# Will this change to a Trainium2 kernel pass its check?

The kernel runs 3 model parts in a row (internlm, longf, tinymoe) on the 8 cores of one Trainium2 chip. It is written with Tile and Bass and kept as a source tree under src/, which a build step joins into one file. The check builds it, runs it in the instruction-level simulator with the race detector on, and compares the outputs with a reference. The source before the change passes.

## The change

~~~diff
--- a/src/common/stream.py
+++ b/src/common/stream.py
@@ -8,7 +8,7 @@
     src: Any
     queue: str = "sync"
 class Stream:
-    def __init__(self, tc, marks, ring=12, soft=3):
+    def __init__(self, tc, marks, ring=12, soft=6):
         self.tc, self.nc, self.marks, self.count = tc, tc.nc, marks, 0
         self.hard = cycle([tc.alloc_semaphore(f"stream_{n}") for n in range(ring)])
         self.soft = cycle([tc.alloc_semaphore(f"soft_{n}") for n in range(soft)])
--- a/src/internlm/output.py
+++ b/src/internlm/output.py
@@ -13,7 +13,7 @@
 def own_first(plan):
     return plan.y_far[:, TILES * FAR_COLUMNS :]
 def project_near(k, link, plan, i):
-    out = project_columns(k, k.outputs, plan, i, plan.w_near, plan.x_near[:, i, :])
+    out = project_columns(k, k.outputs if i else k.lone, plan, i, plan.w_near, plan.x_near[:, i, :])
     if i == 0:
         copy(k.nc, "act", own_first(plan), out[:])
         return
@@ -21,7 +21,7 @@
     copy(k.nc, "dve", y[:], out[:])
     link.gather(plan.y_near[i][:], y[:], "R t c -> S t R c")
 def project_far(k, plan, i):
-    out = project_columns(k, k.far, plan, i, plan.w_far, plan.x_far[:, i, :])
+    out = project_columns(k, k.far if i else k.lone, plan, i, plan.w_far, plan.x_far[:, i, :])
     copy(k.nc, "act", own_far(plan, i), out[:])
 def send_far(link, plan):
     plan.landed = link.to_first([plan.far[:, :, :]], [(lambda rank: plan.far[rank, :, :], plan.y_far[:])])
--- a/src/longf/plan.py
+++ b/src/longf/plan.py
@@ -1,5 +1,5 @@
 from src.common.arena import D
-from src.common.memory import BIASES, EARLY, GATHERED, LATE, PARTS, WEIGHTS2, WORK, WORK_END, X_OWN, Y_ALL
+from src.common.memory import BIASES, EARLY, FIRST, GATHERED, LATE, PARTS, WEIGHTS2, WORK, WORK_END, X_OWN
 from src.common.types import BF16, CORES, F32, P
 from src.longf.config import HALF, HEADS, HIDDEN_STEPS, NEAR, NEAR_OWN, NEAR_TILES, OWN, QKV, ROWS, STEPS, TILES, TOKENS, WIDTH
 class Plan:
@@ -47,7 +47,7 @@
         s = k.area(WORK_END - 1760, WORK_END - 160)
         self.scratch = s.ring("scratch2", [P, 24], F32, 2, "crit2-ffn2")
     def _own(self, k):
-        s = k.area(X_OWN, Y_ALL)
+        s = k.area(FIRST, BIASES)
         self.midT = s.take("mid2T", [P, STEPS, OWN], BF16, "ffn2")
         s = k.area(WEIGHTS2, WEIGHTS2 + 4608)
         self.hidden = s.take("hidden2", [P, HIDDEN_STEPS, TOKENS], BF16, "ffn2-out")
@@ -58,6 +58,6 @@
         s = k.area(GATHERED + 12_288, GATHERED + 20_480)
         self.midT_all = s.take("mid2T_all", [P, CORES, STEPS, OWN], BF16, "attn2-ffn2")
         self.x_own = s.take("x2_own", [P, HALF], BF16, "attn2-ffn2")
-        s = k.area(PARTS, BIASES)
+        s = k.area(PARTS, FIRST)
         self.parts = [s.take("parts2", [P, TILES // 2, WIDTH], BF16, "ffn2") for _ in range(TILES // 2)]
 
--- a/src/score.py
+++ b/src/score.py
@@ -90,18 +90,18 @@
     near_attend(0), mix(4), near_attend(1), near(0), warm(2), near_attend(2), near_attend(3),
     flip_rows(), weigh2(0), mark(2), load_small(), load_lift(0, 1, after=2), load_lift(1, after=2), q(0, 0), q(0, 1), raise_query(), near_out(4),
     near(1), far_out(3), near(2), far_out(2), near(3), near(4), near(5), near(6),
-    turn_query(), weigh2(1), flip2(3), project2(3),
-    merge_gains(), near(7), near(8), mark_sent(3), load_lower(0, after=3), load_lift(2), flip_heads2(3), far_out(4), flip_query(), load_own(),
-    score(0), begin_weights(0),
+    turn_query(), merge_gains(), wake(12),
+    near(7), wake(12), near(8), mark_sent(3), flip2(3), project2(3), load_lower(0, after=3), load_lift(2), weigh2(1), flip_heads2(3), far_out(4),
+    flip_query(), load_own(), score(0), begin_weights(0),
 )
 TINYMOE = (
     flip3(), keep3(), far_out(1), end_weights(0), links(1), flip_weights2(0), mix2(0), weigh2(2), flip_weights2(1), lift(0, 0), mix2(1),
     lift(0, 1), flip_weights2(2), weigh2(3), mix2(2), flip_weights(0), lift(0, 2), lift(0, 3), flip_weights2(3), mix2(3), own(0), mix(0),
     load_lower(1), load_lift(3),
     load_lower(2), lift(1, 0), scales(), lift(1, 1), lift(1, 2), factors(), gate(0), lift(1, 3), gate(1),
-    spread_norm(0), spread_norm(1), far_out(0), near_out(0), send_far(), lower(0), lift(2, 0), lift(2, 1), own(1), lift(2, 2), lift(2, 3), own(2),
+    spread_norm(0), spread_norm(1), lower(0), lift(2, 0), lift(2, 1), own(1), lift(2, 2), lift(2, 3), own(2),
     mark_sent(6), load_lift(4, after=6), load_lower(3), load_lower(4), gate(2), lower(1), expert(3), own_lift(0), own_lift(1), own_lift(2),
-    own_lower(0), own_lower(1), own(3), own_lower(2), own_lower(3), own(4),
+    own_lower(0), own_lower(1), own(3), own_lower(2), own_lower(3), own(4), far_out(0), near_out(0), send_far(),
     store_near(1, 2, 3, 4), store_far(), expert(4), lower(4), finish(0), own(5), own(6), finish(1), finish(2),
 )
 
~~~

## Review

The change moves mid2T to the area FIRST to BIASES, ends the area of parts2 at FIRST, doubles the soft semaphores, uses k.lone in two projections, and reorders the score. Where are FIRST, BIASES, PARTS, X_OWN, Y_ALL and the pool lone defined and used in src?

~~~text
$ grep -rnE '\b(FIRST|BIASES|PARTS|X_OWN|Y_ALL)\b|\blone\b|\bsoft\b' src
src/internlm/plan.py:2:from src.common.memory import FIRST, GATHERED, WORK, WORK_END, X_OWN, Y_ALL
src/internlm/plan.py:16:        self.first_xT = a.sbuf("first_xT", [P, STEPS, P], BF16, FIRST, "attn1-attn2")
src/internlm/plan.py:22:        s = k.area(X_OWN, Y_ALL)
src/internlm/plan.py:26:            i: a.sbuf("y_near", [P, CORES, NEAR_COLUMNS], BF16, Y_ALL + 1536 * (i - 1), "load-attn2") for i in tiles if i
src/internlm/plan.py:28:        self.y_far = a.sbuf("y_far", [P, PACK], BF16, Y_ALL + 6144, "load-attn2")
src/common/stream.py:11:    def __init__(self, tc, marks, ring=12, soft=3):
src/common/stream.py:14:        self.soft = cycle([tc.alloc_semaphore(f"soft_{n}") for n in range(soft)])
src/common/stream.py:17:            group = [(next(self.soft if load.queue == "gpsimd" else self.hard), load) for load in group]
src/common/memory.py:4:X_OWN = WEIGHTS2 + 23_040
src/common/memory.py:5:Y_ALL = X_OWN + 2560
src/common/memory.py:6:PARTS = Y_ALL + 8192
src/common/memory.py:7:FIRST = PARTS + 6144
src/common/memory.py:8:BIASES = FIRST + 4096
src/common/memory.py:9:WORK = BIASES + 1792
src/common/program.py:26:        self.lone = Banks(self.arena, [0])
src/longf/plan.py:2:from src.common.memory import BIASES, EARLY, GATHERED, LATE, PARTS, WEIGHTS2, WORK, WORK_END, X_OWN, Y_ALL
src/longf/plan.py:8:        s = k.area(WEIGHTS2, X_OWN)
src/longf/plan.py:13:        s = k.area(BIASES, WORK)
src/longf/plan.py:50:        s = k.area(X_OWN, Y_ALL)
src/longf/plan.py:61:        s = k.area(PARTS, BIASES)
src/longf/own.py:25:    out = k.lone.take("out2", [P, HALF], F32)
src/longf/own.py:34:    bank = k.lone.take("flip", [P, BLOCKS, P], BF16)
src/longf/own.py:62:    bank = k.lone.take("rows", [P, HALF], F32)
~~~

FIRST is PARTS + 6144, BIASES is FIRST + 4096, first_xT lies at FIRST with lifetime attn1-attn2 (internlm/plan.py:16), and k.lone is Banks on bank 0. Is mid2T or parts2 able to share bytes with first_xT while it is live, and what else does longf/plan.py place there and over which phases?

~~~text
$ cat -n src/longf/plan.py | sed -n '1,64p'
1	from src.common.arena import D
2	from src.common.memory import BIASES, EARLY, GATHERED, LATE, PARTS, WEIGHTS2, WORK, WORK_END, X_OWN, Y_ALL
3	from src.common.types import BF16, CORES, F32, P
4	from src.longf.config import HALF, HEADS, HIDDEN_STEPS, NEAR, NEAR_OWN, NEAR_TILES, OWN, QKV, ROWS, STEPS, TILES, TOKENS, WIDTH
5	class Plan:
6	    def __init__(self, k):
7	        a = k.arena
8	        s = k.area(WEIGHTS2, X_OWN)
9	        self.w_qkv = s.take("w2_qkv", [P, STEPS, QKV], BF16, "load-attn2")
10	        self.w_o = s.take("w2_o", [P, STEPS, WIDTH], BF16, "load-ffn2")
11	        self.w_up = s.take("w2_up", [P, STEPS, HIDDEN_STEPS * P], BF16, "load-ffn2")
12	        self.w_down = s.take("w2_down", [P, HIDDEN_STEPS, WIDTH], BF16, "load-ffn2")
13	        s = k.area(BIASES, WORK)
14	        self.rows = s.take("rows", [ROWS, WIDTH], BF16, "load-ffn2")
15	        self.b_up = s.take("b_up", [HIDDEN_STEPS, P], BF16, "load-ffn2")
16	        self._attention(k)
17	        self._near(k)
18	        self._own(k)
19	    def _attention(self, k):
20	        s = k.area(EARLY, LATE)
21	        self.weights = s.ring("weights2", [P, 3, P], BF16, 4, "attn2-crit2")
22	        self.weightsT = s.ring("weights2T", [P, 3, P], BF16, 4, "attn2-crit2")
23	        self.small = s.ring("small2", [P, 4, HEADS], F32, 4, "attn2-crit2")
24	        self.qkv = s.take("qkv2", [P, TILES, QKV], BF16, "attn2-crit2")
25	        self.qkT = s.take("qk2T", [P, 2, TOKENS], BF16, "attn2-crit2")
26	        s = k.area(WORK, WORK_END - 1760)
27	        self.mix = s.take("mix2", [P, TOKENS], BF16, "attn2-ffn2")
28	        self.mix_all = s.take("mix2_all", [P, CORES, OWN], BF16, "attn2-ffn2")
29	        self.scored, self.weighted, self.flipped = {}, {}, {}
30	    def _near(self, k):
31	        s = k.area(LATE, LATE + 24_576)
32	        self.xT = s.ring("x2T", [P, STEPS, P], BF16, 2, "attn2-crit2")
33	        self.near_wide = s.ring("near_wide", [NEAR, WIDTH], BF16, 1, "crit2")
34	        self.near_mix = s.take("near_mix", [P, NEAR], BF16, "attn2-crit2")
35	        self.near_mix_all = s.take("near_mix_all", [P, CORES, NEAR], BF16, "attn2-crit2")
36	        self.near_mask = s.take("near_mask", [NEAR, NEAR_TILES * P], BF16, "attn2-crit2")
37	        self.picks = [s.take("pick", [P, NEAR], BF16, "attn2-crit2") for _ in range(2)]
38	        self.near_hidden = s.take("near_hidden", [P, HIDDEN_STEPS, NEAR], BF16, "crit2")
39	        self.near_midT = s.take("near_midT", [P, STEPS, NEAR], BF16, "crit2")
40	        self.near_parts = s.take("near_parts", [NEAR, WIDTH], BF16, "attn2-crit2")
41	        self.near_rows = s.take("near_rows", [NEAR_OWN, WIDTH], BF16, "crit2")
42	        self.near_out_rows = s.take("near_out_rows", [NEAR, WIDTH], BF16, "attn2-crit2")
43	        s = k.area(D + 1536, D + 3520)
44	        self.near_owners = s.take("near_owners", [NEAR, NEAR_OWN], BF16, "attn2-out")
45	        self.norms = s.take("norms", [P, 2, HALF], BF16, "attn2-ffn2")
46	        self.params = s.take("params", [P, 2 * STEPS + 1, 8], F32, "attn2-ffn2")
47	        s = k.area(WORK_END - 1760, WORK_END - 160)
48	        self.scratch = s.ring("scratch2", [P, 24], F32, 2, "crit2-ffn2")
49	    def _own(self, k):
50	        s = k.area(X_OWN, Y_ALL)
51	        self.midT = s.take("mid2T", [P, STEPS, OWN], BF16, "ffn2")
52	        s = k.area(WEIGHTS2, WEIGHTS2 + 4608)
53	        self.hidden = s.take("hidden2", [P, HIDDEN_STEPS, TOKENS], BF16, "ffn2-out")
54	        self.wide = s.take("wide2", [P, HALF], BF16, "ffn2-out")
55	        self.y = s.take("y2", [P, HALF], BF16, "ffn2-out")
56	        s = k.area(WEIGHTS2 + 4608, WEIGHTS2 + 13_824)
57	        self.part = s.take("part2", [P, TILES, WIDTH], BF16, "moe")
58	        s = k.area(GATHERED + 12_288, GATHERED + 20_480)
59	        self.midT_all = s.take("mid2T_all", [P, CORES, STEPS, OWN], BF16, "attn2-ffn2")
60	        self.x_own = s.take("x2_own", [P, HALF], BF16, "attn2-ffn2")
61	        s = k.area(PARTS, BIASES)
62	        self.parts = [s.take("parts2", [P, TILES // 2, WIDTH], BF16, "ffn2") for _ in range(TILES // 2)]
~~~

The longf plan places mid2T and parts2 with lifetime ffn2 and hidden2 with ffn2-out; the tile sizes need constants. What are WIDTH, TILES, STEPS, OWN, HALF and the other constants of longf, and which lines read mid2T and parts2?

~~~text
$ grep -rnE '^[A-Z_0-9, ]+ = |first_xT|\.midT\b|\.midT_all|\.parts\b|y_far\b|y_near\b|\.lone|\.outputs\b|k\.far\b' src/longf
src/longf/params.py:3:BLOCKS = 2 * STEPS + 1
src/longf/tokens.py:6:    return before.y_near[FIRST_TILE + j][:].rearrange("t r c -> t (r c)")
src/longf/config.py:1:TOKENS = 512
src/longf/config.py:2:WIDTH = 768
src/longf/config.py:3:TILES = TOKENS // 128
src/longf/config.py:4:HEAD = 64
src/longf/config.py:5:HEADS = 2
src/longf/config.py:6:WORKERS = 6
src/longf/config.py:7:STEPS = WIDTH // 128
src/longf/config.py:8:QKV = 3 * HEADS * HEAD
src/longf/config.py:9:HIDDEN = 3072
src/longf/config.py:10:HIDDEN_STEPS = HIDDEN // 8 // 128
src/longf/config.py:11:OWN = TOKENS // 8
src/longf/config.py:12:ROWS_A_TILE = OWN // TILES
src/longf/config.py:13:HALF = WIDTH // 2
src/longf/config.py:14:SCALE = 0.125
src/longf/config.py:15:EPS = 1e-5
src/longf/config.py:16:WINDOW = 128
src/longf/config.py:17:FIRST_TILE = 1
src/longf/config.py:18:NEAR = 96
src/longf/config.py:19:NEAR_TILES = 3
src/longf/config.py:20:NEAR_OWN = NEAR // 8
src/longf/config.py:21:NORMS = ("g_a", "b_a", "g_m", "b_m")
src/longf/config.py:22:ROW_QKV, ROW_O, ROW_DOWN, ROW_NORMS = 0, 1, 2, 3
src/longf/config.py:23:ROWS = ROW_NORMS + len(NORMS)
src/longf/near.py:10:HALVES = (slice(0, HALF), slice(HALF, WIDTH))
src/longf/plan.py:51:        self.midT = s.take("mid2T", [P, STEPS, OWN], BF16, "ffn2")
src/longf/plan.py:59:        self.midT_all = s.take("mid2T_all", [P, CORES, STEPS, OWN], BF16, "attn2-ffn2")
src/longf/plan.py:62:        self.parts = [s.take("parts2", [P, TILES // 2, WIDTH], BF16, "ffn2") for _ in range(TILES // 2)]
src/longf/own.py:22:BLOCKS = HALF // P
src/longf/own.py:23:LAST = ("g_m", "b_m")
src/longf/own.py:25:    out = k.lone.take("out2", [P, HALF], F32)
src/longf/own.py:34:    bank = k.lone.take("flip", [P, BLOCKS, P], BF16)
src/longf/own.py:39:        scale_and_shift(k.nc, ("dve", "act")[h], plan.midT[:, s, :], bank[:, b, h * OWN : (h + 1) * OWN], gain, bias)
src/longf/own.py:40:    link.gather(plan.midT_all[:], plan.midT[:], "R p s t -> S p R s t")
src/longf/own.py:49:    chain(k.nc, bank[:], [(plan.w_up[:, s, f * P : (f + 1) * P], plan.midT_all[:, :, s, :]) for s in range(STEPS)])
src/longf/own.py:60:    link.scatter(plan.parts[n][:], plan.part[:, tiles, :], "R (S t) j c -> S (R t) j c", t=ROWS_A_TILE)
src/longf/own.py:62:    bank = k.lone.take("rows", [P, HALF], F32)
src/longf/own.py:66:            pair = (plan.midT[:, h * BLOCKS + b, :], k.consts.ident[:])
src/longf/own.py:68:        parts = [(k.consts.owners(j), plan.parts[j // 2][:, j % 2, columns]) for j in range(TILES)]
(44 lines in all)
~~~

parts2 takes 2 tiles of 2*768*2 = 3072 bytes, 6144 in all, which is exactly FIRST minus PARTS, and mid2T takes 6*64*2 = 768 bytes of the 4096 after FIRST. Hazards so far: mid2T on first_xT bytes, first use of bank 0, soft counts, order of engines. Which other area or sbuf calls could lie on those bytes?

~~~text
$ grep -rnE '\.area\(|\.sbuf\(|Banks\(|WEIGHTS2|PHASES|WORK_END' src
src/tinymoe/plan.py:2:from src.common.memory import GATHERED, WORK, WORK_END
src/tinymoe/plan.py:18:            self.gate.append(a.sbuf("gate", [P, STEPS, HIDDEN], BF16, lift, lift_life))
src/tinymoe/plan.py:19:            self.up.append(a.sbuf("up", [P, STEPS, HIDDEN], BF16, lift + MATRIX, lift_life))
src/tinymoe/plan.py:20:            self.down.append(a.sbuf("down", [P, HIDDEN_STEPS, WIDTH], BF16, lower, lower_life))
src/tinymoe/plan.py:21:        s = k.area(WORK + 2048, WORK_END - 1760)
src/tinymoe/plan.py:28:        d = k.area(D + 3520, GATHERED)
src/tinymoe/plan.py:35:        self.hidden = k.area(D, D + 1536).ring("hidden3", [P, HIDDEN_STEPS, TOKENS], BF16, 2, "moe-moe2")
src/tinymoe/plan.py:36:        s = k.area(WORK_END - 160, WORK_END)
src/tinymoe/plan.py:40:        s = k.area(GATHERED + 4096, GATHERED + 12_288)
src/tinymoe/plan.py:43:        self.part = a.sbuf("part3", [TOKENS, WIDTH], BF16, C, "moe2-out")
src/internlm/plan.py:2:from src.common.memory import FIRST, GATHERED, WORK, WORK_END, X_OWN, Y_ALL
src/internlm/plan.py:9:        self.x = [a.sbuf("x", [P, WIDTH], BF16, C + 4096 * i, "load-attn1") for i in tiles]
src/internlm/plan.py:10:        s, self.w = k.area(C + 20_480, C + 36_864), [[None] * len(WEIGHTS) for _ in range(CHUNKS)]
src/internlm/plan.py:16:        self.first_xT = a.sbuf("first_xT", [P, STEPS, P], BF16, FIRST, "attn1-attn2")
src/internlm/plan.py:17:        self.mix_all = [a.sbuf("mix_all", [P, CORES, QUERIES, P], BF16, GATHERED + 4096 * i, "load-proj1") for i in tiles]
src/internlm/plan.py:18:        s = k.area(D + 28_672, D + 36_864)
src/internlm/plan.py:22:        s = k.area(X_OWN, Y_ALL)
src/internlm/plan.py:26:            i: a.sbuf("y_near", [P, CORES, NEAR_COLUMNS], BF16, Y_ALL + 1536 * (i - 1), "load-attn2") for i in tiles if i
src/internlm/plan.py:28:        self.y_far = a.sbuf("y_far", [P, PACK], BF16, Y_ALL + 6144, "load-attn2")
src/internlm/plan.py:32:        self.gain = a.sbuf("gain", [P, WIDTH], BF16, B + 25_600, "load-attn1")
src/internlm/plan.py:33:        self.gain_row = a.sbuf("gain_row", [1, WIDTH], BF16, B + 29_696, "load")
src/internlm/plan.py:34:        s = k.area(WORK, WORK_END)
src/common/arena.py:8:PHASES = ("load", "attn1", "proj1", "attn2", "crit2", "ffn2", "moe", "moe2", "out")
src/common/arena.py:21:        first, last = (PHASES.index(x) for x in (life.split("-") * 2)[:2])
src/common/arena.py:46:        return self.arena.sbuf(name, shape, dtype, self._room(name, shape, dtype), life)
src/common/memory.py:3:WEIGHTS2 = CONSTANTS_END
src/common/memory.py:4:X_OWN = WEIGHTS2 + 23_040
src/common/memory.py:10:WORK_END = END
src/common/program.py:13:        self.flips = Banks(self.arena, [0, 1])
src/common/program.py:14:        self.spread = Banks(self.arena, [2, 3, 4, 5])
src/common/program.py:15:        self.pairs = Banks(self.arena, [2, 3])
src/common/program.py:16:        self.wide = Banks(self.arena, [2, 3, 4, 5], width=2)
src/common/program.py:17:        self.turns = Banks(self.arena, [5, 4])
src/common/program.py:18:        self.mixes = Banks(self.arena, [5])
src/common/program.py:19:        self.heads = Banks(self.arena, [6, 7])
src/common/program.py:20:        self.outputs = Banks(self.arena, [7])
src/common/program.py:21:        self.far = Banks(self.arena, [6, 7])
src/common/program.py:22:        self.near = Banks(self.arena, [2, 3])
src/common/program.py:23:        self.scores = Banks(self.arena, [4, 5, 0, 1, 4, 5, 4, 5, 4, 5])
src/common/program.py:24:        self.sums = Banks(self.arena, [6, 7])
(56 lines in all)
~~~

program.py:26 builds k.lone as Banks on bank 0. Which banks do the other pools hold?

~~~text
$ cat -n src/common/program.py | sed -n '1,80p'
1	from src.common.arena import END, SMALL, Area, Arena, Banks
2	from src.common.consts import Consts
3	from src.common.order import Marks
4	from src.common.stream import Stream
5	CONSTANTS_END = SMALL + 1312
6	class Program:
7	    def __init__(self, tc, ins, outs, stack):
8	        self.tc, self.nc, self.ins, self.outs = tc, tc.nc, ins, outs
9	        self.arena = Arena(tc, stack)
10	        self.consts = Consts(self.nc, Area(self.arena, SMALL, CONSTANTS_END))
11	        self.marks = Marks(tc)
12	        self.stream = Stream(tc, self.marks)
13	        self.flips = Banks(self.arena, [0, 1])
14	        self.spread = Banks(self.arena, [2, 3, 4, 5])
15	        self.pairs = Banks(self.arena, [2, 3])
16	        self.wide = Banks(self.arena, [2, 3, 4, 5], width=2)
17	        self.turns = Banks(self.arena, [5, 4])
18	        self.mixes = Banks(self.arena, [5])
19	        self.heads = Banks(self.arena, [6, 7])
20	        self.outputs = Banks(self.arena, [7])
21	        self.far = Banks(self.arena, [6, 7])
22	        self.near = Banks(self.arena, [2, 3])
23	        self.scores = Banks(self.arena, [4, 5, 0, 1, 4, 5, 4, 5, 4, 5])
24	        self.sums = Banks(self.arena, [6, 7])
25	        self.lifts = Banks(self.arena, [2, 3, 4, 5])
26	        self.lone = Banks(self.arena, [0])
27	        self.own = Banks(self.arena, [0, 4, 5])
28	    def area(self, start=CONSTANTS_END, end=END):
29	        return Area(self.arena, start, end)
~~~

In the old score far_out(0), near_out(0) and send_far stood before lower(0); now they follow own(4), with own(5) and own(6) after store_far. Which own steps take bank 0 from k.lone, and does any keep a bank 0 tile open from own(4) to own(5)?

~~~text
$ cat -n src/longf/own.py | sed -n '1,80p'
1	from src.common.evac import copy
2	from src.common.norms import scale_and_shift, standardize_pairs
3	from src.common.pe import chain, cut, flip
4	from src.common.types import ALU, BF16, CORES, F32, FN, P
5	from src.longf.config import (
6	    EPS,
7	    HALF,
8	    HIDDEN_STEPS,
9	    NORMS,
10	    OWN,
11	    ROW_DOWN,
12	    ROW_NORMS,
13	    ROW_O,
14	    ROWS,
15	    ROWS_A_TILE,
16	    STEPS,
17	    TILES,
18	    TOKENS,
19	    WORKERS,
20	)
21	from src.longf.params import norm_of, up_bias
22	BLOCKS = HALF // P
23	LAST = ("g_m", "b_m")
24	def project(k, plan):
25	    out = k.lone.take("out2", [P, HALF], F32)
26	    k.nc.tensor.matmul(out[:], lhsT=k.consts.ident[:], rhs=plan.x_own[:], start=True, stop=False, skip_group_check=True)
27	    pairs = [(k.consts.row(ROW_O, ROWS, OWN), plan.rows[:]), *((plan.mix_all[:, r, :], plan.w_o[:, r, :]) for r in range(WORKERS))]
28	    for n, (lhsT, w) in enumerate(pairs):
29	        for h in range(2):
30	            columns, last = w[:, h * HALF : (h + 1) * HALF], n == len(pairs) - 1
31	            k.nc.tensor.matmul(out[h * OWN : (h + 1) * OWN, :], lhsT=lhsT, rhs=columns, start=False, stop=last, skip_group_check=True)
32	    standardize_pairs(k.nc, plan.wide[:], out[:], EPS, plan.scratch.take(), k.consts.half[:])
33	def gather_mid(k, link, plan):
34	    bank = k.lone.take("flip", [P, BLOCKS, P], BF16)
35	    flip(k.nc, bank, cut(plan.wide[:]), k.consts.ident)
36	    for s in range(STEPS):
37	        h, b = divmod(s, BLOCKS)
38	        gain, bias = norm_of(plan, "a", s)
39	        scale_and_shift(k.nc, ("dve", "act")[h], plan.midT[:, s, :], bank[:, b, h * OWN : (h + 1) * OWN], gain, bias)
40	    link.gather(plan.midT_all[:], plan.midT[:], "R p s t -> S p R s t")
41	def spread_norm(k, plan, n):
42	    out = k.sums.take("spread", [P, HALF], F32)
43	    for h in range(2):
44	        row = k.consts.row(ROW_NORMS + NORMS.index(LAST[n]), ROWS, OWN)
45	        chain(k.nc, out[h * OWN : (h + 1) * OWN, :], [(row, plan.rows[:, h * HALF : (h + 1) * HALF])])
46	    copy(k.nc, "act", plan.norms[:, n, :], out[:])
47	def lift(k, plan, f):
48	    bank = k.own.take("hidden2", [P, TOKENS], F32)
49	    chain(k.nc, bank[:], [(plan.w_up[:, s, f * P : (f + 1) * P], plan.midT_all[:, :, s, :]) for s in range(STEPS)])
50	    out = plan.hidden[:, f, :].rearrange("p (j r t) -> p r j t", j=TILES, r=CORES)
51	    tokens = bank[:].rearrange("p (r j t) -> p r j t", j=TILES, r=CORES)
52	    k.nc.scalar.activation(out, tokens, FN.Gelu_apprx_tanh, bias=up_bias(plan, f))
53	def lower(k, plan, j, h):
54	    bank = k.own.take("down2", [P, HALF], F32)
55	    tokens, columns = slice(j * P, (j + 1) * P), slice(h * HALF, (h + 1) * HALF)
56	    chain(k.nc, bank[:], [(plan.hidden[:, f, tokens], plan.w_down[:, f, columns]) for f in range(HIDDEN_STEPS)])
57	    copy(k.nc, ("act", "dve")[h], plan.part[:, j, columns], bank[:])
58	def scatter_parts(link, plan, n):
59	    tiles = slice(2 * n, 2 * n + 2)
60	    link.scatter(plan.parts[n][:], plan.part[:, tiles, :], "R (S t) j c -> S (R t) j c", t=ROWS_A_TILE)
61	def finish(k, plan):
62	    bank = k.lone.take("rows", [P, HALF], F32)
63	    for h in range(2):
64	        rows, columns = bank[h * OWN : (h + 1) * OWN, :], slice(h * HALF, (h + 1) * HALF)
65	        for b in range(BLOCKS):
66	            pair = (plan.midT[:, h * BLOCKS + b, :], k.consts.ident[:])
67	            k.nc.tensor.matmul(rows[:, b * P : (b + 1) * P], lhsT=pair[0], rhs=pair[1], start=b == 0, stop=False, skip_group_check=True)
68	        parts = [(k.consts.owners(j), plan.parts[j // 2][:, j % 2, columns]) for j in range(TILES)]
69	        pairs = [(k.consts.row(ROW_DOWN, ROWS, OWN), plan.rows[:, columns]), *parts]
70	        for n, (lhsT, rhs) in enumerate(pairs):
71	            k.nc.tensor.matmul(rows, lhsT=lhsT, rhs=rhs, start=False, stop=n == len(pairs) - 1, skip_group_check=True)
72	    standardize_pairs(k.nc, plan.wide[:], bank[:], EPS, plan.scratch.take(), k.consts.half[:])
73	    for out, op, n in ((plan.wide, ALU.mult, 0), (plan.y, ALU.add, 1)):
74	        k.nc.vector.tensor_tensor(out[:], plan.wide[:], plan.norms[:, n, :], op)
75	def send(link, plan):
76	    y = plan.y[:].rearrange("p (s t) -> p s t", s=STEPS)
77	    plan.landed = link.to_first([plan.midT_all[:]], [(lambda rank: plan.midT_all[:, rank], y)])
78	def store_output(k, plan):
79	    tiles = k.outs[1][:, :].rearrange("(j r t) (h c) -> h j t r c", j=TILES, t=ROWS_A_TILE, h=2)
80	    for h, queue in enumerate((k.nc.scalar, k.nc.sync)):
~~~

own.py shows k.lone tiles out2, flip and rows. The output steps use plan tiles of the first model. Where do first_xT, x_near, x_far, w_near, w_far, far and y_far lie, and until which phase?

~~~text
$ cat -n src/internlm/plan.py | sed -n '1,60p'
1	from src.common.arena import A, B, C, D, Ring
2	from src.common.memory import FIRST, GATHERED, WORK, WORK_END, X_OWN, Y_ALL
3	from src.common.types import BF16, CORES, F32, P
4	from src.internlm.config import ANGLE_PARTS, CHUNKS, FAR_COLUMNS, HEAD, NEAR_COLUMNS, PACK, QUERIES, STEPS, TILES, TURNED, WEIGHTS, WIDTH
5	class Plan:
6	    def __init__(self, k):
7	        a = k.arena
8	        tiles = range(TILES)
9	        self.x = [a.sbuf("x", [P, WIDTH], BF16, C + 4096 * i, "load-attn1") for i in tiles]
10	        s, self.w = k.area(C + 20_480, C + 36_864), [[None] * len(WEIGHTS) for _ in range(CHUNKS)]
11	        for w in (1, 2, 0):
12	            for c in range(CHUNKS):
13	                name, width = WEIGHTS[w]
14	                self.w[c][w] = s.take(name, [P, STEPS // CHUNKS, width], BF16, "load-attn1" if w else "load-attn2")
15	        self.xT = Ring(a, "xT", [P, STEPS, P], BF16, D, 2, "attn1")
16	        self.first_xT = a.sbuf("first_xT", [P, STEPS, P], BF16, FIRST, "attn1-attn2")
17	        self.mix_all = [a.sbuf("mix_all", [P, CORES, QUERIES, P], BF16, GATHERED + 4096 * i, "load-proj1") for i in tiles]
18	        s = k.area(D + 28_672, D + 36_864)
19	        self.w_near = s.take("w_near", [P, CORES, QUERIES, NEAR_COLUMNS], BF16, "load-proj1")
20	        self.w_far = s.take("w_far", [P, CORES, QUERIES, FAR_COLUMNS], BF16, "load-proj1")
21	        self.y = Ring(a, "y", [P, NEAR_COLUMNS], BF16, B + 24_576, 3, "proj1-attn2")
22	        s = k.area(X_OWN, Y_ALL)
23	        self.x_near = s.take("x_near", [P, TILES, NEAR_COLUMNS], BF16, "load-proj1")
24	        self.x_far = s.take("x_far", [P, TILES, FAR_COLUMNS], BF16, "load-proj1")
25	        self.y_near = {
26	            i: a.sbuf("y_near", [P, CORES, NEAR_COLUMNS], BF16, Y_ALL + 1536 * (i - 1), "load-attn2") for i in tiles if i
27	        }
28	        self.y_far = a.sbuf("y_far", [P, PACK], BF16, Y_ALL + 6144, "load-attn2")
29	        self.far = k.nc.dram_tensor("far", [CORES, P, PACK], BF16)
30	        self.junk = Ring(a, "junk", [P, WIDTH], BF16, A + 24_576, 1, "load-attn1")
31	        self.xg = Ring(a, "xg", [P, WIDTH], BF16, A + 28_672, 2, "load-attn1")
32	        self.gain = a.sbuf("gain", [P, WIDTH], BF16, B + 25_600, "load-attn1")
33	        self.gain_row = a.sbuf("gain_row", [1, WIDTH], BF16, B + 29_696, "load")
34	        s = k.area(WORK, WORK_END)
35	        self.angles = [
36	            [s.take(name, [P, len(part), HEAD // 2], BF16, "load-attn1") for name in ("cos", "sin")] for part in ANGLE_PARTS
37	        ]
38	        self.root = s.take("root", [P, TILES], F32, "load-attn1")
39	        self.mean_square = s.take("mean_square", [P, TILES], F32, "load-attn1")
40	        self.squares = s.take("squares", [P, 2], F32, "load-attn1")
41	        self.raw = s.ring("raw", [P, TURNED, HEAD], BF16, 1, "attn1")
42	        self.qk = s.ring("qk", [P, TURNED, HEAD], BF16, 1, "attn1")
43	        self.part = s.ring("part", [P, 2, TURNED, HEAD], BF16, 1, "attn1")
44	        self.qkT = s.take("qkT", [P, TILES, TURNED, P], BF16, "attn1")
45	        self.v = s.take("v", [P, TILES, HEAD], BF16, "attn1")
46	        self.weights = s.ring("weights", [P, TILES, P], BF16, 2, "attn1")
47	        self.weightsT = s.ring("weightsT", [P, TILES, QUERIES, P], BF16, 1, "attn1")
48	        self.small = s.ring("small", [P, 4, QUERIES], F32, 4, "attn1")
49	        self.mix = s.ring("mix", [P, QUERIES, P], BF16, 3, "attn1")
50	        self.scaled, self.flipped, self.projected, self.raws, self.heads = {}, {}, {}, {}, {}
51	        self.scores, self.scored, self.weighted = {}, {}, {}
52	    def angles_of(self, i):
53	        part = next(n for n, tiles in enumerate(ANGLE_PARTS) if i in tiles)
54	        return [t[:, i - ANGLE_PARTS[part][0], :] for t in self.angles[part]]
~~~

mix_all[0] lies at GATHERED, w_near at D + 28672, all marked load-proj1, and x_near at X_OWN. What does the tinymoe plan place over those bytes, and in which phases?

~~~text
$ cat -n src/tinymoe/plan.py | sed -n '1,60p'
1	from src.common.arena import A, B, C, D
2	from src.common.memory import GATHERED, WORK, WORK_END
3	from src.common.types import BF16, F32, P
4	from src.tinymoe.config import EXPERTS, HIDDEN, HIDDEN_STEPS, SOURCE_WIDTH, STEPS, TOKENS, WIDTH
5	MATRIX = 12_288
6	PLACES = (
7	    (A, "attn1-moe", A + 2 * MATRIX, "attn2-moe"),
8	    (B, "load-moe", B + 2 * MATRIX, "crit2-moe"),
9	    (C + MATRIX, "ffn2-moe", C, "moe"),
10	    (A, "moe2", A + 2 * MATRIX, "moe2"),
11	    (B, "moe2", B + 2 * MATRIX, "moe2"),
12	)
13	class Plan:
14	    def __init__(self, k):
15	        a = k.arena
16	        self.gate, self.up, self.down = [], [], []
17	        for lift, lift_life, lower, lower_life in PLACES:
18	            self.gate.append(a.sbuf("gate", [P, STEPS, HIDDEN], BF16, lift, lift_life))
19	            self.up.append(a.sbuf("up", [P, STEPS, HIDDEN], BF16, lift + MATRIX, lift_life))
20	            self.down.append(a.sbuf("down", [P, HIDDEN_STEPS, WIDTH], BF16, lower, lower_life))
21	        s = k.area(WORK + 2048, WORK_END - 1760)
22	        self.hT = s.take("hT", [P, STEPS, TOKENS], BF16, "moe-moe2")
23	        self.gated = s.ring("gated", [P, HIDDEN_STEPS, TOKENS], F32, 2, "moe-moe2")
24	        self.lifted = s.ring("lifted", [P, HIDDEN_STEPS, TOKENS], F32, 2, "moe-moe2")
25	        self.root = s.take("root3", [P, TOKENS], F32, "moe-moe2")
26	        self.factor = s.take("factor", [P, EXPERTS, TOKENS], F32, "moe-moe2")
27	        source = SOURCE_WIDTH // P
28	        d = k.area(D + 3520, GATHERED)
29	        self.scale = d.take("scale3", [TOKENS, 1], F32, "moe")
30	        self.high = d.take("high", [TOKENS, 1], BF16, "moe")
31	        self.low = d.take("low", [TOKENS, 1], F32, "moe")
32	        self.scales = d.take("scales", [TOKENS, 2, TOKENS], BF16, "moe")
33	        self.yT = d.take("yT", [P, source, TOKENS], BF16, "moe-moe2")
34	        self.squares = d.take("squares", [P, source, TOKENS], BF16, "moe")
35	        self.hidden = k.area(D, D + 1536).ring("hidden3", [P, HIDDEN_STEPS, TOKENS], BF16, 2, "moe-moe2")
36	        s = k.area(WORK_END - 160, WORK_END)
37	        self.gain_raw = s.take("gain3", [P, STEPS // 2, 2], BF16, "attn2-moe2")
38	        self.merged = s.take("merged", [P, 2, STEPS], F32, "attn2-moe2")
39	        self.gates = s.take("gates", [TOKENS, EXPERTS], BF16, "attn2-moe2")
40	        s = k.area(GATHERED + 4096, GATHERED + 12_288)
41	        self.parts = s.take("parts3", [TOKENS, WIDTH], BF16, "ffn2-out")
42	        self.y_all = s.take("y3_all", [TOKENS, WIDTH], BF16, "ffn2-out")
43	        self.part = a.sbuf("part3", [TOKENS, WIDTH], BF16, C, "moe2-out")
~~~

Plan tinymoe puts parts3 and y3_all at GATHERED + 4096 to GATHERED + 12288, past mix_all[0], and hidden3, scales, yT between D and GATHERED. Nothing printed so far places a second tile at D + 28672 or at mix_all[0]. The soft ring grows from 3 to 6 semaphores. Where do the load calls with queue gpsimd stand, and which lines read first_xT?

~~~text
$ grep -rnE 'gpsimd|stream\.load|first_xT|plan\.flipped|Load\(' src
src/tinymoe/tokens.py:35:    nc.gpsimd.tensor_tensor(plan.scale[:], plan.scale[:], k.consts.half[:TOKENS, :], ALU.pow)
src/tinymoe/loads.py:5:    yield Load(plan.gates, plan.gates[:], k.ins["tinymoe_gates"][:, :])
src/tinymoe/loads.py:6:    yield Load(plan.gain_raw, plan.gain_raw[:], k.ins["tinymoe_g_m"][:].rearrange("(s p b) -> p s b", p=P, b=2), "gpsimd")
src/tinymoe/loads.py:11:        yield Load(tile, out[:, rows, :], src[:, rows, :])
src/schedule.py:43:        self.k.stream.load(loads, self.mark)
src/schedule.py:46:        self.core, self.pool_core = self.k.nc.sync.partition_id(), self.k.nc.gpsimd.partition_id()
src/schedule.py:127:            "mark_sent": lambda n: k.marks.pass_by(k.nc.gpsimd, n),
src/internlm/tokens.py:25:    k.nc.gpsimd.tensor_tensor(plan.mean_square[:, i : i + 1], plan.squares[:, 0:1], plan.squares[:, 1:2], ALU.add)
src/internlm/tokens.py:32:    k.nc.gpsimd.tensor_copy(plan.x_near[:, i, :], plan.x[i][:, near_columns(core)])
src/internlm/tokens.py:33:    k.nc.gpsimd.tensor_copy(plan.x_far[:, i, :], plan.x[i][:, far_columns(core)])
src/internlm/tokens.py:35:    xT = plan.flipped[i] = plan.xT.take() if i else plan.first_xT
src/internlm/plan.py:16:        self.first_xT = a.sbuf("first_xT", [P, STEPS, P], BF16, FIRST, "attn1-attn2")
src/internlm/loads.py:9:        yield Load(tile, tile[:], src[:, c * size : (c + 1) * size, :])
src/internlm/loads.py:13:        yield Load(tile, tile[:], k.ins[f"internlm_{name}"][rows, :].rearrange("(i p) e -> p i e", p=P))
src/internlm/loads.py:15:    x = [Load(plan.x[i], plan.x[i][:], k.ins["internlm_x"][i * P : (i + 1) * P, :]) for i in range(TILES)]
src/internlm/loads.py:16:    yield Load(plan.gain_row, plan.gain_row[:], k.ins["internlm_g_a"][:].unsqueeze(0), "scalar")
src/internlm/loads.py:30:        yield Load(tile, tile[:], src, "gpsimd")
src/internlm/qkv.py:13:    out, xT = plan.projected[i], plan.flipped[i]
src/common/stream.py:17:            group = [(next(self.soft if load.queue == "gpsimd" else self.hard), load) for load in group]
src/common/order.py:11:            self.hold(self.tc.nc.gpsimd, n)
src/common/consts.py:7:    nc.gpsimd.affine_select(
src/common/consts.py:20:        nc.gpsimd.memset(self.ident[:], 1.0)
src/common/consts.py:22:        nc.gpsimd.memset(self.owned[:], 0.0)
src/common/consts.py:24:        nc.gpsimd.memset(self.upto[:], 0.0)
src/common/consts.py:26:        nc.gpsimd.memset(self.half[:], -0.5)
src/common/consts.py:27:        nc.gpsimd.memset(self.eighth[:], 1.0 / CORES)
src/common/consts.py:30:        self.nc.gpsimd.memset(self.one[:], 1.0)
src/common/consts.py:31:        self.nc.gpsimd.memset(self.since[:], 0.0)
src/common/norms.py:5:    nc.gpsimd.tensor_scalar_add(out, value, eps)
src/common/norms.py:6:    nc.gpsimd.tensor_tensor(out, out, half, ALU.pow)
src/common/norms.py:14:    nc.gpsimd.tensor_tensor(root, safe, half, ALU.pow)
src/common/norms.py:34:    nc.gpsimd.tensor_tensor(root, var, half, ALU.pow)
src/longf/tokens.py:8:    plan.flipped[j] = plan.xT.take()
src/longf/tokens.py:11:    copy(k.nc, "act" if j == TILES - 1 else "dve", plan.flipped[j][:], bank[:])
src/longf/near.py:14:        nc.gpsimd.memset(pick[:], 1.0)
src/longf/near.py:16:    nc.gpsimd.memset(plan.near_mask[:], 0.0)
src/longf/loads.py:14:        yield Load(plan.w_qkv, plan.w_qkv[:, :, columns], by_step(k.ins[f"longf_w_{name}"][:, mine]), "gpsimd")
src/longf/loads.py:16:    k.nc.gpsimd.memset(plan.rows[ROW_QKV : ROW_QKV + 1, 3 * HEAD_COLUMNS :], 0.0)
src/longf/loads.py:20:        yield Load(plan.rows, plan.rows[ROW_QKV : ROW_QKV + 1, columns], k.ins[f"longf_b_{name}"][mine].unsqueeze(0))
src/longf/loads.py:22:        yield Load(plan.rows, plan.rows[row : row + 1, :], k.ins[f"longf_{name}"][:].unsqueeze(0))
(43 lines in all)
~~~

schedule.py:127 binds mark_sent. Which function does each number of own bind, where is hold_sends, and what stands in the table after line 99?

~~~text
$ cat -n src/schedule.py | sed -n '100,179p'
100	            lambda: near.begin_projection(k, p, self.one),
101	            lambda: near.end_projection(k, p),
102	            lambda: near.norm_mid(k, p),
103	            lambda: near.flip_mid(k, p),
104	            lambda: near.lift(k, p),
105	            lambda: near.begin_lower(k, p),
106	            lambda: near.lower(k, self.link, p),
107	            lambda: near.sum_parts(k, p),
108	            lambda: near.norm_sums(k, self.link, p),
109	        )
110	        near_attention = (
111	            lambda: attention2.score_heads(k, p, group),
112	            lambda: attention2.soften(k, p, group),
113	            lambda: attention2.flip_weights(k, p, group),
114	            lambda: (attention2.mix_values(k, p, group, p.near_mix[:]), attention2.gather_near(self.link, p)),
115	        )
116	        own_steps = (
117	            lambda: attention2.scatter_own(self.link, p),
118	            lambda: own.project(k, p),
119	            lambda: own.gather_mid(k, self.link, p),
120	            lambda: own.scatter_parts(self.link, p, 0),
121	            lambda: own.scatter_parts(self.link, p, 1),
122	            lambda: own.finish(k, p),
123	            lambda: own.send(self.link, p),
124	        )
125	        return {
126	            "mark": lambda n: k.marks.pass_by(k.nc.tensor, n),
127	            "mark_sent": lambda n: k.marks.pass_by(k.nc.gpsimd, n),
128	            "hold_sends": lambda n: k.marks.hold_sends(n),
129	            "late_consts": lambda: k.consts.late(),
130	            "wake": lambda n: keep_warm(k.nc, k.flips.take("warm", [P, P], F32)[:], k.consts.ident[:], n),
131	            "warm": lambda n, bank=0: keep_warm(k.nc, k.arena.psum("warm", [P, 512], F32, bank)[:], p.w_o[:, 0, 0:512], 2 * n),
132	            "near_consts": lambda: near.constants(k, p),
133	            "flip_rows": lambda: params2.flip_rows(k, p),
134	            "spread_norm": lambda n: own.spread_norm(k, p, n),
135	            "flip2": lambda j: tokens2.flip_tokens(k, p, self.one, j),
136	            "project2": lambda j: qkv2.project(k, p, j),
137	            "flip_heads2": lambda j: qkv2.flip_heads(k, p, j),
138	            "links": lambda n: (near_links, last_links)[n](),
139	            "load_heads": lambda: self.load(loads2.head_loads(k, p, self.pool_core)),
140	            "load_biases": lambda: self.load(loads2.bias_loads(k, p, self.core)),
141	            "load_rows": lambda: self.load(loads2.row_loads(k, p)),
142	            "load_own": lambda: loads2.load_own_rows(k, p, self.one),
143	            "weigh2": lambda j: attention2.weigh(k, p, tile(j)),
144	            "flip_weights2": lambda j: attention2.flip_weights(k, p, tile(j)),
145	            "mix2": lambda j: attention2.mix_values(k, p, tile(j), attention2.owned(p, j)),
146	            "near_attend": lambda n: near_attention[n](),
147	            "near": lambda n: near_steps[n](),
148	            "own": lambda n: own_steps[n](),
149	            "own_lift": lambda f: own.lift(k, p, f),
150	            "own_lower": lambda j: [own.lower(k, p, j, h) for h in range(2)],
151	        }
152	    def tinymoe(self):
153	        k, p = self.k, self.three
154	        sums, hidden = {}, {}
155	        def lift(x, *quarters):
156	            for quarter in quarters or range(4):
157	                experts3.lift(k, p, x, quarter, sums.setdefault(x, []))
158	        def gate(x):
159	            hidden[x] = experts3.gate(k, p, x, sums[x])
160	        pipeline = Pipeline(k.tc)
161	        def step(x):
162	            hidden[x] = pipeline.step(k, p, x, hidden[x - 1], self.sums)
163	        def lower(x):
164	            if x == 0:
165	                self.sums = experts3.output_banks(k)
166	            experts3.lower(k, p, x, hidden[x], self.sums)
167	        last_steps = (
168	            lambda: (output3.partial(k, p, self.sums), output3.scatter(self.link, p)),
169	            lambda: output3.finish(k, self.link, p, self.two.near_owners[:]),
170	            lambda: self.link.collect(
171	                [self.two.landed, p.landed],
172	                lambda: (own.store_output(k, self.two), output3.store(k, p)),
173	                ENGINE.SP,
174	                ENGINE.Activation,
175	            ),
176	        )
177	        return {
178	            "load_small": lambda: self.load(loads3.small_loads(k, p)),
179	            "load_lift": lambda x, *which: self.load(loads3.lift_loads(k, p, x, which or (0, 1))),
~~~

order.py holds the marks that mark, mark_sent and after use. What do pass_by, hold and hold_sends wait for?

~~~text
$ cat -n src/common/order.py | sed -n '1,30p'
1	class Marks:
2	    def __init__(self, tc):
3	        self.tc, self.sems = tc, {}
4	    def pass_by(self, engine, n):
5	        self.sems[n] = self.tc.alloc_semaphore(f"mark_{n}")
6	        engine.nop().then_inc(self.sems[n], 1)
7	    def hold(self, queue, n):
8	        queue.wait_ge(self.sems[n], 1)
9	    def hold_sends(self, n):
10	        with self.tc.tile_critical(name=f"hold_{n}", done={}):
11	            self.hold(self.tc.nc.gpsimd, n)
~~~

Banks remain: wake now takes a k.flips tile twice between near(6) and near(8), and flip2(3), project2(3), weigh2(1) move past near(7), near(8). Which lines take a tile of each pool?

~~~text
$ grep -rnE 'k\.(flips|spread|pairs|wide|turns|mixes|heads|outputs|far|near|scores|sums|lifts|lone|own)\b|arena\.psum' src
src/tinymoe/tokens.py:19:        bank = k.flips.take("flip", [P, SOURCE_STEPS // 2, TOKENS], BF16)
src/tinymoe/tokens.py:32:    total = k.sums.take("squares", [TOKENS, 1], F32)
src/tinymoe/tokens.py:43:    root = k.sums.take("root", [P, TOKENS], F32)
src/tinymoe/tokens.py:46:    factor = k.sums.take("factor", [P, EXPERTS, TOKENS], F32)
src/tinymoe/experts.py:6:    return [k.lifts.take("lift", [P, HIDDEN_STEPS, TOKENS], F32) for _ in range(count)]
src/tinymoe/experts.py:42:    return [k.arena.psum("down3", [TOKENS, BANK_COLUMNS], F32, bank) for bank in (1, 6, 7)][: WIDTH // BANK_COLUMNS]
src/tinymoe/output.py:13:        columns, total = slice(c * BANK_COLUMNS, (c + 1) * BANK_COLUMNS), k.arena.psum("total3", [OWN, BANK_COLUMNS], F32, bank)
src/schedule.py:130:            "wake": lambda n: keep_warm(k.nc, k.flips.take("warm", [P, P], F32)[:], k.consts.ident[:], n),
src/schedule.py:131:            "warm": lambda n, bank=0: keep_warm(k.nc, k.arena.psum("warm", [P, 512], F32, bank)[:], p.w_o[:, 0, 0:512], 2 * n),
src/internlm/tokens.py:15:        columns, bank = slice(n * size, (n + 1) * size), k.spread.take("gain", [P, size], F32)
src/internlm/tokens.py:38:        bank = k.flips.take("flip", [P, HALF, P], BF16)
src/internlm/output.py:16:    out = project_columns(k, k.outputs, plan, i, plan.w_near, plan.x_near[:, i, :])
src/internlm/output.py:24:    out = project_columns(k, k.far, plan, i, plan.w_far, plan.x_far[:, i, :])
src/internlm/attention.py:9:    ring = k.pairs if i < BANK_TILES else k.wide
src/internlm/attention.py:34:        bank = (k.flips if i in LATER else k.turns).take("turn", [P, count, P], BF16)
src/internlm/attention.py:39:    out = (k.sums if i in LATER else k.mixes).take("mix", [HEAD, QUERIES, P], F32)
src/internlm/qkv.py:11:    plan.projected[i] = k.heads.take("qkv", [P, QKV], F32)
src/internlm/qkv.py:42:    bank = k.flips.take("flip", [P, len(heads), P], BF16)
src/common/arena.py:55:        return self.arena.psum(name, shape, dtype, bank)
src/longf/params.py:8:    bank = k.flips.take("flip", [P, BLOCKS, 8], BF16)
src/longf/tokens.py:9:    bank = k.flips.take("flip", [P, STEPS, P], BF16)
src/longf/near.py:21:    return [k.near.take(name, [count, HALF], F32) for _ in range(2)]
src/longf/near.py:41:        bank = k.flips.take("flip", [P, STEPS // 2, NEAR], BF16)
src/longf/near.py:48:    bank = k.sums.take("near_hidden", [P, HIDDEN_STEPS, NEAR], F32)
src/longf/own.py:25:    out = k.lone.take("out2", [P, HALF], F32)
src/longf/own.py:34:    bank = k.lone.take("flip", [P, BLOCKS, P], BF16)
src/longf/own.py:42:    out = k.sums.take("spread", [P, HALF], F32)
src/longf/own.py:48:    bank = k.own.take("hidden2", [P, TOKENS], F32)
src/longf/own.py:54:    bank = k.own.take("down2", [P, HALF], F32)
src/longf/own.py:62:    bank = k.lone.take("rows", [P, HALF], F32)
src/longf/attention.py:23:    out = k.scores.take("score2", [group.count, width], F32)
src/longf/attention.py:44:        bank = k.flips.take("flip", [P, len(group.keys), group.count], BF16)
src/longf/attention.py:51:    sums = k.sums.take("mix2", [P, group.count], F32)
src/longf/qkv.py:7:    out = k.sums.take("qkv2", [P, QKV], F32)
src/longf/qkv.py:12:    bank = k.flips.take("flip", [P, 2, P], BF16)
~~~

The takers of k.flips, k.sums, k.scores and k.near are listed, and lower(0) holds bank 1, 6 and perhaps 7 through experts.py:42, so k.far and k.outputs would meet it but k.lone is bank 0. Open points are the supply of semaphores, the placement of mark 3 and mark 6, and Tile's own handling of overlapping tiles. Does the changed kernel pass the check?

## Verdict

1. The change moves mid2T, sends far_out(0), near_out(0) and send_far behind own(4), puts both projections in bank 0, doubles the soft ring and reorders LONGF.
2. SBUF: x_near is now read after own(2) writes mid2T, so the old place at X_OWN would clash. At FIRST, mid2T takes 6*64*2 = 768 bytes; parts2 takes 2*3072 = 6144 bytes and ends at FIRST. first_xT is read through qkv.py:13, with q(0, 1) in LONGF before own(2). In the plans read, no later tile covers mix_all[0], w_near or w_far.
3. Banks: experts.py:42 names 1, 6 and 7, so lower(0) likely holds 6 and 7 across the moved projections. Bank 0 is taken after own_lower's tiles, which are copied out, and before "rows" in own(5).
4. Two wakes keep the k.flips parity; the orders of k.sums and k.scores takes stay. flip2(3) and project2(3) still precede load_lift(2).
5. Open: the supply of semaphores, and a hang on mark 3 or 6. mark_sent(3) still follows near(8) and mark_sent(6) still follows own(2), so a hang weighs most yet is unlikely. The kernel likely passes.

Forecast: passes.

## The check

~~~text
tile_stack_internlm_longf_tinymoe.py: 40 modules, 1568 lines
Relative error of output 0 in the simulator: 3.709e-03
Relative error of output 1 in the simulator: 6.801e-03
Relative error of output 2 in the simulator: 7.680e-03
1 passed
~~~

## What the pass rests on

The run passed with relative errors below 8e-03. The candidate is the place of mid2T: at X_OWN it would lie on x_near, which near_out(0) uses after own(2). How do the Tile pages describe two tiles placed on the same bytes, the release of a tile, and the order on one engine?

~~~text
$ grep -rnE 'overlap|offset=|released?|slot|program order|in trace order' docs/trainium-docs/programming-models/02-tile.md
(library or docs, not printed)
~~~

The break also rests on which bytes x_near covers. What are NEAR_COLUMNS, FAR_COLUMNS and TILES of the first model?

~~~text
$ grep -rnE 'NEAR_COLUMNS|FAR_COLUMNS|^TILES|^PACK|^READ' src/internlm/config.py
3:TILES = TOKENS // 128
14:READ = 768
15:NEAR_COLUMNS = READ // 8
16:FAR_COLUMNS = (WIDTH - READ) // 8
17:PACK = TILES * FAR_COLUMNS + NEAR_COLUMNS
~~~

02-tile.md line 48 says of tiles placed with offset= that the first write of one waits for the last use of those written before it on the same bytes. Line 206 says of a tc.manual_schedule region that the build stops if an instruction needs a slot which nothing but a later instruction on its own engine frees. NEAR_COLUMNS is 768 // 8 = 96, so x_near covers at least 5*96*2 = 960 bytes, more than mid2T's 768. Does mid2T back at X_OWN make such a cycle?

The place of mid2T at FIRST keeps it off x_near. With mid2T at X_OWN, its first write in own(2) must wait for the last use of x_near, the matmul of near_out(0), now after own(4). The matmuls of own_lift stand ahead of near_out(0) on the tensor engine, read mid2T_all, and likely take bank 0 after the "flip" tile that the same mid2T writes release. So own(2) waits for near_out(0), which waits behind own_lift, which waits for own(2). The phases ffn2 and load-proj1 do not overlap, so the arena should stay silent.

~~~diff
--- a/src/longf/plan.py
+++ b/src/longf/plan.py
@@ -47,7 +47,7 @@
         s = k.area(WORK_END - 1760, WORK_END - 160)
         self.scratch = s.ring("scratch2", [P, 24], F32, 2, "crit2-ffn2")
     def _own(self, k):
-        s = k.area(FIRST, BIASES)
+        s = k.area(X_OWN, X_OWN + 2560)
         self.midT = s.take("mid2T", [P, STEPS, OWN], BF16, "ffn2")
         s = k.area(WEIGHTS2, WEIGHTS2 + 4608)
         self.hidden = s.take("hidden2", [P, HIDDEN_STEPS, TOKENS], BF16, "ffn2-out")
~~~

A deadlock at the build is likely: Tile's scheduler should stop because the first write of mid2T waits for the release of x_near, while the tensor engine cannot reach near_out(0) past own_lift. The 8 cores should never run.

~~~text
tile_stack_internlm_longf_tinymoe.py: 40 modules, 1568 lines
E   concourse.bass_interp.DeadlockException: Deadlock detected!
E   Tile mid2T_68_180 (needed by I-3197, InstTensorScalarPtr from src/common/norms.py:22) is waiting for a slot of tag 'mid2T_68' (without tag= or offset=, a tile's tag is its name) of pool 'arena' (bufs=1); live tiles on the bytes of that tag's free slots: x_near_27_139.
E   If tiles on the same bytes must be live at the same time, give one of them other bytes, for example with offset= or a larger ring window.
Core 0 deadlocked waiting for tile slot mid2T_68_180 (space=SB, bytes=98304, tag=Some("mid2T_68_arena_97")) in I-3197
(cores stuck: [0]; every core's waits and its program are in check.log)
1 failed
~~~

## Why

In src/longf/plan.py the change moves mid2T from X_OWN, where x_near lies, to FIRST, where first_xT lies; q(0, 1), which reads first_xT, stands before own(2). src/score.py now puts near_out(0), which reads x_near, after own(2), which writes mid2T, and after own_lift, whose matmuls read mid2T_all, gathered from mid2T. With mid2T alone put back at X_OWN, Tile's scheduler stopped the build: mid2T waited for a slot while x_near was live on its bytes. That run bears out the placement; the runs do not isolate bank 0 from k.lone, the six soft semaphores or the LONGF reorder. In these runs, the kernel held where the uses of the tile formerly on mid2T's bytes stood before own(2) in the score, and failed where one such use, near_out(0)'s read of x_near, stood after it.

Read before the verdict: src/longf/plan.py:1-64, src/common/program.py:1-80, src/longf/own.py:1-80, src/internlm/plan.py:1-60, src/tinymoe/plan.py:1-60, src/schedule.py:100-179, src/common/order.py:1-30.
